# Will this change to a Trainium2 kernel pass its check?

The kernel runs 3 model parts in a row (bertl, olmo1, exaone) on the 8 cores of one Trainium2 chip. It is written with Tile and Bass and kept as a source tree under src/, which a build step joins into one file. The check builds it, runs it in the instruction-level simulator with the race detector on, and compares the outputs with a reference. The source before the change passes.

## The change

~~~diff
--- a/src/bertl/close.py
+++ b/src/bertl/close.py
@@ -1,5 +1,5 @@
 from src.bertl.config import A, B, CHUNKS, EPS, VECTORS
-from src.common import rows, vectors
+from src.common import rows, shares, vectors
 from src.common.base import P
 from src.common.order import after, end
 def run(k, name):
@@ -13,14 +13,9 @@
         nc.tensor.matmul(bank[:, 0 : g.width], t["ident"][:], t[f"b_x1{name}"][:], start=True, stop=False, skip_group_check=True)
         vectors.add(k, bank, t[f"b_vec{name}"][:, VECTORS.index("b_down"), :], g.parts, g.width)
         blocks = g.width // P
-        for b in range(blocks):
-            for r in range(8):
-                for q in range(g.parts):
-                    c = q * blocks + b
-                    ins = nc.tensor.matmul(bank[q * g.tok : (q + 1) * g.tok, b * P : (b + 1) * P], src[c // each][:, r, c % each, :], t["ident"][:], start=False, stop=r == 7, skip_group_check=True)
-                if not r and not b:
-                    k.pe[1].up(ins)
-        pe.up(ins)
+        first, last = shares.add(k, bank, g.tok, range(g.parts), blocks, lambda q, b, r: src[(q * blocks + b) // each][:, r, (q * blocks + b) % each, :], begun=True)
+        k.pe[1].up(first)
+        pe.up(last)
         after(nc.vector, pe)
         rowz = bank[:, 0 : g.width]
         mean, rstd = rows.stats(k, rowz, g, tmp[:], sbank, EPS)
--- a/src/bertl/ffn.py
+++ b/src/bertl/ffn.py
@@ -1,4 +1,5 @@
 from src.bertl.config import A, B, CHUNKS
+from src.common import shares
 from src.common.base import ACT, P
 from src.common.order import end
 def up(k, name, chunk):
@@ -27,27 +28,9 @@
             end(ends, made, *k.bank[0:4])
         end(ends, made, xg, t["b_wup"])
 def down(k, name, chunk):
-    nc, t, g = k.nc, k.t, A if name == "A" else B
-    made, by_ve, by_ac = k.pe[1], k.ve[0], k.ac[1]
-    hid, out, n = t[f"b_hid{name}"], t[f"b_yp{name}{chunk}"], 8 * g.tok
-    blocks = 8 // len(CHUNKS[name])
-    to = out[:].rearrange("p s (b c) -> p s b c", c=g.tok)
-    with k.section(f"b_down{name}{chunk}") as ends:
-        for i in range(blocks):
-            bank, c = k.bank[4 + i % 4], (chunk * blocks + i) * P
-            if i >= 4:
-                nc.tensor.wait_ge(*((by_ve if i % 2 else by_ac).sem, (i - 4) // 2 + 1))
-            for j in range(4):
-                ins = nc.tensor.matmul(bank[:, 0:n], t["b_wdn"][:, j, c : c + P], hid[:, j, :], start=j == 0, stop=j == 3)
-            made.up(ins)
-            src = bank[:, 0:n].rearrange("p (s c) -> p s c", s=8)
-            if i % 2:
-                nc.vector.wait_ge(made.sem, i + 1)
-                by_ve.up(nc.vector.tensor_copy(to[:, :, i, :], src))
-            else:
-                nc.scalar.wait_ge(made.sem, i + 1)
-                by_ac.up(nc.scalar.copy(to[:, :, i, :], src))
-        end(ends, made, t["b_wdn"], hid)
-        end(ends, by_ve, out, k.bank[5], k.bank[7])
-        end(ends, by_ac, out, k.bank[4], k.bank[6])
+    t, g = k.t, A if name == "A" else B
+    n = 8 // len(CHUNKS[name])
+    weights = [[t["b_wdn"][:, j, c * P : (c + 1) * P] for j in range(4)] for c in range(chunk * n, chunk * n + n)]
+    hid = t[f"b_hid{name}"]
+    shares.make(k, f"b_down{name}{chunk}", weights, [hid[:, j, :] for j in range(4)], (t["b_wdn"], hid), t[f"b_yp{name}{chunk}"], g.tok, k.bank[4:8])
 
--- /dev/null
+++ b/src/common/shares.py
@@ -0,0 +1,36 @@
+from src.common.base import P
+from src.common.order import end
+def make(k, name, weights, moving, tensors, out, tok, banks, to=None):
+    nc, n = k.nc, 8 * tok
+    made, by_ve, by_ac = k.pe[2], k.ve[1], k.ac[1]
+    to = out[:].rearrange("p s (b c) -> p s b c", c=tok) if to is None else to
+    with k.section(name) as ends:
+        for i, tiles in enumerate(weights):
+            bank = banks[i % len(banks)]
+            if i >= len(banks):
+                nc.tensor.wait_ge(*((by_ve if i % 2 else by_ac).sem, (i - len(banks)) // 2 + 1))
+            for j, w in enumerate(tiles):
+                ins = nc.tensor.matmul(bank[:, 0:n], w, moving[j], start=j == 0, stop=j == len(tiles) - 1)
+            made.up(ins)
+            src = bank[:, 0:n].rearrange("p (s c) -> p s c", s=8)
+            if i % 2:
+                nc.vector.wait_ge(made.sem, i + 1)
+                by_ve.up(nc.vector.tensor_copy(to[:, :, i, :], src))
+            else:
+                nc.scalar.wait_ge(made.sem, i + 1)
+                by_ac.up(nc.scalar.copy(to[:, :, i, :], src))
+        end(ends, made, *tensors)
+        used = banks[: len(weights)]
+        end(ends, by_ac, out, *used[0::2])
+        if len(weights) > 1:
+            end(ends, by_ve, out, *used[1::2])
+def add(k, bank, tok, parts, blocks, share, begun):
+    first = None
+    for b in range(blocks):
+        for r in range(8):
+            for q in parts:
+                to = bank[q * tok : (q + 1) * tok, b * P : (b + 1) * P]
+                ins = k.nc.tensor.matmul(to, share(q, b, r), k.t["ident"][:], start=not begun and r == 0, stop=r == 7, skip_group_check=True)
+                first = first or ins
+    return first, ins
+
--- a/src/olmo1/close.py
+++ b/src/olmo1/close.py
@@ -1,4 +1,5 @@
-from src.common.base import ALU, P
+from src.common import shares
+from src.common.base import ALU
 from src.common.order import after, end
 from src.olmo1.config import PARTS, part_of
 def target(k, name, part):
@@ -11,12 +12,10 @@
     bank, rows = k.bank[7 if name == "A" else 4], rows_of(parts)
     src = [t[f"o_yg{i}"][:].rearrange("p r (b c) -> p r b c", c=32) for i in range(3)]
     with k.section(f"o_close{name}{parts[0]}") as ends:
-        for b in range(4):
-            for r in range(8):
-                for q in (q for i in parts for q in PARTS[i]):
-                    i, at = part_of(4 * q + b)
-                    ins = nc.tensor.matmul(bank[q * 32 : q * 32 + 32, b * P : (b + 1) * P], src[i][:, r, at, :], t["ident"][:], start=r == 0, stop=r == 7)
-        pe.up(ins)
+        def share(q, b, r):
+            i, at = part_of(4 * q + b)
+            return src[i][:, r, at, :]
+        pe.up(shares.add(k, bank, 32, [q for i in parts for q in PARTS[i]], 4, share, begun=False)[1])
         after(nc.vector, pe)
         ve.up(nc.vector.tensor_tensor(target(k, name, parts[0])[rows, :], bank[rows, :], t[f"o_x1{name}"][rows, :], ALU.add))
         end(ends, pe, *(t[f"o_yg{i}"] for i in parts), t["ident"])
--- a/src/olmo1/ffn.py
+++ b/src/olmo1/ffn.py
@@ -1,3 +1,4 @@
+from src.common import shares
 from src.common.base import ACT, ALU, P
 from src.common.order import after, end
 from src.olmo1.config import part_of
@@ -79,28 +80,9 @@
         if done.n:
             end(ends, done, hid)
 def down(k, name, lo, hi):
-    nc, t = k.nc, k.t
-    made, by_ve, by_ac = k.pe[2], k.ve[1], k.ac[1]
-    hid, out = t["o_hid"], t[f"o_yp{part_of(lo)[0]}"]
-    to = out[:].rearrange("p s (b c) -> p s b c", c=32)
-    with k.section(f"o_down{name}{lo}") as ends:
-        for i, c in enumerate(range(lo, hi)):
-            bank = k.bank[i % 4]
-            if i >= 4:
-                nc.tensor.wait_ge(*((by_ve if i % 2 else by_ac).sem, (i - 4) // 2 + 1))
-            for j in range(8):
-                ins = nc.tensor.matmul(bank[:, 0:256], t[f"o_wd{j}"][:, c * P : (c + 1) * P], hid[:, j, :], start=j == 0, stop=j == 7)
-            made.up(ins)
-            src = bank[:, 0:256].rearrange("p (s c) -> p s c", s=8)
-            if i % 2:
-                nc.vector.wait_ge(made.sem, i + 1)
-                by_ve.up(nc.vector.tensor_copy(to[:, :, part_of(c)[1], :], src))
-            else:
-                nc.scalar.wait_ge(made.sem, i + 1)
-                by_ac.up(nc.scalar.copy(to[:, :, part_of(c)[1], :], src))
-        end(ends, made, hid, *(t[f"o_wd{j}"] for j in range(8)))
-        n = min(hi - lo, 4)
-        if n > 1:
-            end(ends, by_ve, out, *(k.bank[i] for i in range(1, n, 2)))
-        end(ends, by_ac, out, *(k.bank[i] for i in range(0, n, 2)))
+    t, wd = k.t, [k.t[f"o_wd{j}"] for j in range(8)]
+    part, at = part_of(lo)
+    weights = [[w[:, c * P : (c + 1) * P] for w in wd] for c in range(lo, hi)]
+    out = t[f"o_yp{part}"][:].rearrange("p s (b c) -> p s b c", c=32)[:, :, at : at + hi - lo, :]
+    shares.make(k, f"o_down{name}{lo}", weights, [t["o_hid"][:, j, :] for j in range(8)], (t["o_hid"], *wd), t[f"o_yp{part}"], 32, k.bank[0:4], out)
 
--- a/src/schedule.py
+++ b/src/schedule.py
@@ -47,7 +47,7 @@
         o_tables.run(k)
         bridge(k, 3, 10)
         o_loads.projections(k, "qk", gate=(k.pe[0], 1))
-        o_loads.output(k, 0, 4)
+        o_loads.output(k, 0, 4, piece=2048)
         e_loads.past(k, "k", 0, 2)
         b_ffn.up(k, "A", 0)
         b_out.flip(k, "B", B)
~~~

## Review

The diff changes the call o_loads.output(k, 0, 4) in src/schedule.py to pass piece=2048 and moves two down bodies and the matmul loops of two close bodies into src/common/shares.py, with b_down now using k.pe[2] and k.ve[1] instead of k.pe[1] and k.ve[0]. This look starts from the schedule hunk: in what order do the sections and loads run, and does any call share a semaphore in time with b_down?

~~~text
$ cat -n src/schedule.py | sed -n '1,80p'
1	from src.bertl import attend as b_attend, close as b_close, ffn as b_ffn, flip as b_flip, loads as b_loads, out as b_out
2	from src.bertl import plan as b_plan
3	from src.bertl.config import A, B, CHUNKS, GROUPS
4	from src.common import consts
5	from src.common.base import BF
6	from src.common.exchange import gather, meeting, scatter
7	from src.common.first import Stores, to_first
8	from src.common.warm import bridge
9	from src.exaone import attend as e_attend, close as e_close, ffn as e_ffn, keys as e_keys, loads as e_loads, out as e_out
10	from src.exaone import plan as e_plan, qkv as e_qkv
11	from src.olmo1 import attend as o_attend, close as o_close, enter as o_enter, ffn as o_ffn, fold as o_fold, loads as o_loads, out as o_out
12	from src.olmo1 import plan as o_plan, qkv as o_qkv, tables as o_tables
13	from src.olmo1.config import PARTS
14	LIFE = ["start", "b_flip", "b_qkv", "b_attend", "b_out", "b_up", "b_down", "b_close", "o_enter", "o_qkv", "o_attend", "o_out", "e_keys"]
15	LIFE += ["o_ffnA", "o_closeA", "e_qkv", "e_attend", "e_flip", "e_mix", "o_upB", "e_out", "e_norm", "e_ffn", "o_downB", "o_closeB", "e_close", "end"]
16	def place(k, arena):
17	    for table in (consts.table("start", "end"), b_plan.table(), o_plan.table(), e_plan.table()):
18	        arena.place(table, LIFE)
19	def run(k):
20	    k.stores = Stores(k)
21	    bertl(k)
22	    olmo1(k)
23	    group_b(k)
24	def bertl(k):
25	    t = k.t
26	    b_loads.first(k)
27	    consts.make(k.nc, t)
28	    b_loads.vectors(k)
29	    o_loads.first(k)
30	    b_loads.second(k, gate=(k.pe[2], 2))
31	    bridge(k, 7, 14)
32	    b_flip.run(k)
33	    b_attend.run(k)
34	    with meeting(k, [t["b_got"]]) as m:
35	        scatter(m, 0, t["b_got"][:], t["b_mix"][:])
36	    b_out.spread(k, ("g_a", "b_a"))
37	    b_out.residual(k)
38	    bridge(k, 7, 8)
39	    b_out.project(k)
40	    with meeting(k, [t[f"b_xg{c}"] for c in ("A0", "A1", "B0")]) as m:
41	        b_out.norm(k, "A", A)
42	        b_out.flip(k, "A", A)
43	        for i in range(2):
44	            gather(m, i, t[f"b_xgA{i}"][:], t[f"b_x1tA{i}"][:])
45	        b_out.norm(k, "B", B)
46	        b_out.spread(k, ("g_m", "b_m"))
47	        o_tables.run(k)
48	        bridge(k, 3, 10)
49	        o_loads.projections(k, "qk", gate=(k.pe[0], 1))
50	        o_loads.output(k, 0, 4)
51	        e_loads.past(k, "k", 0, 2)
52	        b_ffn.up(k, "A", 0)
53	        b_out.flip(k, "B", B)
54	        gather(m, 2, t["b_xgB0"][:], t["b_x1tB0"][:])
55	        b_ffn.up(k, "A", 1)
56	    with meeting(k, [t[f"b_yg{c}"] for c in ("A0", "A1", "B0")]) as m:
57	        for i, (n, _) in enumerate(GROUPS):
58	            if i:
59	                b_ffn.up(k, n, 0)
60	            for j, c in enumerate(CHUNKS[n]):
61	                b_ffn.down(k, n, j)
62	                scatter(m, 2 * i + j, t[f"b_yg{c}"][:], t[f"b_yp{c}"][:])
63	            o_fold.run(k, "qk"[i])
64	    o_loads.projections(k, "v", gate=(k.pe[1], 1))
65	    e_loads.past(k, "k", 2, 4)
66	    o_loads.output(k, 4, 5)
67	    b_close.run(k, "A")
68	    with meeting(k, [t["o_ng0"], t["o_ng1"]]) as m:
69	        o_enter.run(k)
70	        for c in range(2):
71	            gather(m, c, t[f"o_ng{c}"][:], t[f"o_nt{c}"][:])
72	    o_fold.run(k, "v")
73	    b_close.run(k, "B")
74	    o_enter.residual(k)
75	    bridge(k, 7, 8)
76	def olmo1(k):
77	    t = k.t
78	    o_loads.gain(k)
79	    o_loads.output(k, 5, 16, gate=(k.pe[3], 1))
80	    o_loads.hidden(k, "g", (0, 2, 4, 6), piece=512)
~~~

Lines 49, 50 and 64 of src/schedule.py show the qk projections gated on (k.pe[0], 1), the output load of the hunk with no gate of its own, and the v projections at line 64 gated on (k.pe[1], 1) just after the b_down sections that moved off pe[1]. This look follows gate and piece: how is a gate turned into a wait, and where are pe[1] and pe[2] incremented or waited on?

~~~text
$ grep -rnE 'gate|piece|pe\[[12]\]|ve\[[01]\]' src
src/olmo1/tables.py:5:    pe, ve = k.pe[0], k.ve[0]
src/olmo1/ffn.py:14:def gates_begin(k, name):
src/olmo1/ffn.py:15:    made = k.pe[1]
src/olmo1/ffn.py:16:    with k.section(f"o_gates{name}0") as ends:
src/olmo1/ffn.py:22:def gates(k, name):
src/olmo1/ffn.py:25:    with k.section(f"o_gates{name}1") as ends:
src/olmo1/ffn.py:40:    made, done = k.pe[0], k.ve[0]
src/olmo1/ffn.py:50:def gate_up(k, name, lo, hi):
src/olmo1/ffn.py:52:    made = {"g": k.pe[0], "u": k.pe[1]}
src/olmo1/ffn.py:53:    acted, done = k.ac[0], k.ve[0]
src/olmo1/ffn.py:83:    made, by_ve, by_ac = k.pe[2], k.ve[1], k.ac[1]
src/olmo1/loads.py:10:def projections(k, names, gate=None):
src/olmo1/loads.py:11:    k.stream.feed("o_raw", [(k.t[f"o_raw{n}"], [(k.t[f"o_raw{n}"][:], k.ins[f"olmo1_w_{n}"][:, :].rearrange("(k p) c -> p k c", p=P))]) for n in names], gate=gate)
src/olmo1/loads.py:12:def output(k, lo, hi, gate=None, piece=512):
src/olmo1/loads.py:14:    k.stream.feed(f"o_wo{lo}", [(k.t[f"o_wo{i}"], [(k.t[f"o_wo{i}"][:], wo[i * P : (i + 1) * P, :])]) for i in range(lo, hi)], gate=gate, piece=piece)
src/olmo1/loads.py:15:def hidden(k, n, which, gate=None, piece=2048):
src/olmo1/loads.py:16:    src = k.ins["olmo1_w_gate" if n == "g" else "olmo1_w_up"]
src/olmo1/loads.py:19:    k.stream.feed(f"o_w{n}{which[0]}", list(zip(tiles, parts)), gate=gate, piece=piece)
src/olmo1/loads.py:22:def down(k, gate=None):
src/olmo1/loads.py:24:    k.stream.feed("o_wd", [(k.t[f"o_wd{j}"], [(k.t[f"o_wd{j}"][:], wd[j * P : (j + 1) * P, :])]) for j in range(8)], gate=gate)
src/olmo1/attend.py:11:    mixed, kept, scaled = k.pe[2], k.ac[1], k.ve[3]
src/olmo1/qkv.py:9:    first, turned = k.ve[0], k.ve[1]
src/olmo1/out.py:17:                    k.pe[1].up(ins)
src/main.py:7:COLS = {"bertl": "w_q w_k w_v w_up", "olmo1": "w_q w_k w_v w_gate w_up", "exaone": "w_q w_k w_v w_gate w_up"}
src/bertl/flip.py:11:    flipped, by_ve, by_ac = k.pe[0], k.ve[0], k.ac[0]
src/bertl/close.py:22:                    k.pe[1].up(ins)
src/bertl/ffn.py:31:    made, by_ve, by_ac = k.pe[1], k.ve[0], k.ac[1]
src/bertl/loads.py:14:def second(k, gate):
src/bertl/loads.py:17:    k.stream.feed("b_wo", [(t[f"b_wo{i}"], [(t[f"b_wo{i}"][:], wo[:, 2 * i : 2 * i + 2, :])]) for i in range(4)], gate=gate)
src/schedule.py:30:    b_loads.second(k, gate=(k.pe[2], 2))
src/schedule.py:49:        o_loads.projections(k, "qk", gate=(k.pe[0], 1))
src/schedule.py:64:    o_loads.projections(k, "v", gate=(k.pe[1], 1))
src/schedule.py:79:    o_loads.output(k, 5, 16, gate=(k.pe[3], 1))
src/schedule.py:80:    o_loads.hidden(k, "g", (0, 2, 4, 6), piece=512)
src/schedule.py:91:    o_loads.hidden(k, "g", (1, 3, 5, 7), gate=(k.pe[1], 1), piece=512)
src/schedule.py:100:        o_loads.hidden(k, "u", range(8), gate=(k.pe[1], 1))
src/schedule.py:103:        o_ffn.gates_begin(k, "A")
src/schedule.py:105:        o_ffn.gates(k, "A")
src/schedule.py:137:    o_ffn.gate_up(k, "B", 0, 3)
src/schedule.py:142:    e_loads.past(k, "v", 0, 4, gate=(k.pe[0], 1))
(59 lines in all)
~~~

The result shows gate and piece passed on to k.stream.feed in src/olmo1/loads.py, default piece 512 in output, and src/bertl/close.py line 22 as a pe[1] increment after the q loop; the conversion to a wait was not shown. This look follows stream.feed and section: where are they defined, and which class holds up, sem and the reset of counts?

~~~text
$ grep -rnE 'class |def |stream = |Stream\(|Sem' src/common
src/common/first.py:4:def to_first(k, cc, i, recv, sends):
src/common/first.py:16:class Stores:
src/common/first.py:17:    def __init__(self, k):
src/common/first.py:19:    def put(self, out, src):
src/common/warm.py:3:def fill(k, bank, n):
src/common/warm.py:8:def bridge(k, bank, n):
src/common/arena.py:4:class Arena:
src/common/arena.py:5:    def __init__(self, k, stack):
src/common/arena.py:10:    def place(self, table, life):
src/common/arena.py:19:def _product(shape):
src/common/stream.py:2:class Stream:
src/common/stream.py:3:    def __init__(self, k):
src/common/stream.py:6:    def feed(self, name, loads, queue=None, gate=None, piece=65536):
src/common/order.py:2:class Count:
src/common/order.py:3:    def __init__(self, tc, name):
src/common/order.py:5:    def up(self, ins, by=1):
src/common/order.py:9:class Kit:
src/common/order.py:10:    def __init__(self, tc, ins, outs):
src/common/order.py:17:    def section(self, name):
src/common/order.py:28:def end(ends, count, *tensors, at=None):
src/common/order.py:30:def after(engine, count):
src/common/rows.py:5:class Group:
src/common/rows.py:10:    def mean(self):
src/common/rows.py:12:def stats(k, z, g, tmp, bank, eps):
src/common/rows.py:29:def apply(k, out, z, mean, rstd, gain, bias, scratch):
src/common/rows.py:38:def flip(k, outs, src, banks, width):
src/common/consts.py:19:def table(first, last):
src/common/consts.py:21:def make(nc, t):
src/common/consts.py:22:    def fill(name, value):
src/common/consts.py:24:    def bands(name, steps, value):
src/common/consts.py:27:    def keep(name, pattern, op, value, base=0, mult=1):
src/common/vectors.py:4:def add(k, bank, rows, parts, width):
src/common/vectors.py:6:def spread(k, name, jobs, banks):
src/common/exchange.py:4:def meeting(k, recvs, stream=None):
src/common/exchange.py:7:def scatter(cc, i, recv, send):
src/common/exchange.py:10:def gather(cc, i, recv, send):
src/common/exchange.py:13:def gather_dram(cc, i, recv, send):
src/common/softmax.py:2:class Softmax:
src/common/softmax.py:3:    def __init__(self, k, width, sbank, tbank, p, sm, inv, by_act=()):
src/common/softmax.py:9:    def copied_at(self, u):
(47 lines in all)
~~~

The result places Stream.feed at src/common/stream.py line 6 and Count, Kit, section, end and after in src/common/order.py. This look reads the stream file from the feed call in src/olmo1/loads.py: how does piece split a load, on which queue does it run, and how are its semaphores counted?

~~~text
$ cat -n src/common/stream.py | sed -n '1,30p'
1	RING = 16
2	class Stream:
3	    def __init__(self, k):
4	        self.k, self.i = k, 0
5	        self.sems = [k.tc.alloc_semaphore(f"load{i}") for i in range(RING)]
6	    def feed(self, name, loads, queue=None, gate=None, piece=65536):
7	        nc = self.k.nc
8	        queue = queue or nc.sync
9	        for i in range(0, len(loads), RING):
10	            done = {}
11	            with self.k.tc.tile_critical(name=f"{name}{i}", done=done):
12	                if gate and not i:
13	                    queue.wait_ge(gate[0].sem, gate[0].past + gate[0].n + gate[1])
14	                for tensor, parts in loads[i : i + RING]:
15	                    sem = self.sems[self.i % RING]
16	                    self.i += 1
17	                    for dst, src in parts:
18	                        queue.dma_start(out=dst, in_=src, max_dma_last_dim=piece).then_inc(sem, 16)
19	                    done[sem, 16 * len(parts)] = [tensor[:]]
~~~

The earlier listing puts Count, Kit, section, end and after in src/common/order.py, which is where the semaphores named in shares.make get their counts. This look asks: are counts cleared per section, when, and what does end wait for and release?

~~~text
$ cat -n src/common/order.py | sed -n '1,40p'
1	from contextlib import contextmanager
2	class Count:
3	    def __init__(self, tc, name):
4	        self.sem, self.n, self.past = tc.alloc_semaphore(name), 0, 0
5	    def up(self, ins, by=1):
6	        ins.then_inc(self.sem, by)
7	        self.n += by
8	        return self.n
9	class Kit:
10	    def __init__(self, tc, ins, outs):
11	        self.tc, self.nc, self.ins, self.outs = tc, tc.nc, ins, outs
12	        for name, n in (("pe", 4), ("ac", 4), ("ve", 5), ("po", 3)):
13	            setattr(self, name, [Count(tc, f"{name}{i}") for i in range(n)])
14	        self.counts = [*self.pe, *self.ac, *self.ve, *self.po]
15	        self.t = {}
16	    @contextmanager
17	    def section(self, name):
18	        for c in self.counts:
19	            c.past, c.n = c.past + c.n, 0
20	        ends, done = [], {}
21	        with self.tc.tile_critical(name=name, done=done):
22	            yield ends
23	            for c in self.counts:
24	                if c.n:
25	                    done[c.sem, c.n] = []
26	            for c, n, tensors in ends:
27	                done.setdefault((c.sem, n), []).extend(x[:] for x in tensors)
28	def end(ends, count, *tensors, at=None):
29	    ends.append((count, count.n if at is None else at, tensors))
30	def after(engine, count):
31	    engine.wait_ge(count.sem, count.n)
~~~

Stream.feed takes its wait as past plus n plus the gate count at build time, and each dma_start adds 16 whatever piece is; order.py rolls n into past at each section. Open hazards: the absolute gates on pe[1], counts of pe[2] and ve[1] reached by others, late increment on first, part slices in o_down, the larger piece. This look follows the olmo1 calls in the schedule: which lo, hi pairs, gates and close parts come there?

~~~text
$ cat -n src/schedule.py | sed -n '76,152p'
76	def olmo1(k):
77	    t = k.t
78	    o_loads.gain(k)
79	    o_loads.output(k, 5, 16, gate=(k.pe[3], 1))
80	    o_loads.hidden(k, "g", (0, 2, 4, 6), piece=512)
81	    o_qkv.run(k)
82	    y0 = {n: k.nc.dram_tensor(f"y0{n}", [8, 128, g.width], BF) for n, g in GROUPS}
83	    with meeting(k, list(y0.values()), "first0") as m:
84	        for i, n in enumerate("AB"):
85	            to_first(k, m, i, y0[n][:, :, :], lambda r: [(y0[n][r, :, :], t[f"b_y0{n}"][:])])
86	    o_attend.run(k)
87	    with meeting(k, [t["o_got"]]) as m:
88	        scatter(m, 0, t["o_got"][:].rearrange("p r h c -> p r (h c)"), t["o_mix"][:].rearrange("p s h c -> p s (h c)"))
89	    o_out.spread(k)
90	    bridge(k, 7, 12)
91	    o_loads.hidden(k, "g", (1, 3, 5, 7), gate=(k.pe[1], 1), piece=512)
92	    o_out.project(k)
93	    with meeting(k, [t[f"o_hg{n}{c}"] for n in "AB" for c in range(2)]) as m:
94	        o_out.norm(k, "A")
95	        o_out.flip(k, "A")
96	        for c in range(2):
97	            gather(m, c, t[f"o_hgA{c}"][:], t[f"o_htA{c}"][:])
98	        o_out.norm(k, "B")
99	        e_keys.run(k)
100	        o_loads.hidden(k, "u", range(8), gate=(k.pe[1], 1))
101	        o_loads.down(k)
102	        e_loads.queries(k)
103	        o_ffn.gates_begin(k, "A")
104	        o_out.flip(k, "B")
105	        o_ffn.gates(k, "A")
106	        o_ffn.ups(k, "A")
107	        for c in range(2):
108	            gather(m, 2 + c, t[f"o_hgB{c}"][:], t[f"o_htB{c}"][:])
109	    for n, g in GROUPS:
110	        store_y0(k, g, 256 if n == "A" else 0, t[f"b_y0{n}"], y0[n])
111	    with meeting(k, [t[f"o_yg{i}"] for i in range(3)]) as m:
112	        for i, (lo, hi) in enumerate(((0, 8), (8, 12), (12, 16))):
113	            o_ffn.down(k, "A", lo, hi)
114	            scatter(m, i, t[f"o_yg{i}"][:], t[f"o_yp{i}"][:])
115	def store_y0(k, g, at, own, others):
116	    for q in range(g.parts):
117	        part, col = slice(q * g.tok, (q + 1) * g.tok), slice(q * g.width, (q + 1) * g.width)
118	        k.stores.put(k.outs[0][at : at + g.tok, col], own[part, :])
119	        rest = k.outs[0][at + g.tok : at + 8 * g.tok, col].rearrange("(r i) c -> r i c", i=g.tok)
120	        k.stores.put(rest, others[1:8, part, :])
121	def send_rows(k, m, i, part=None):
122	    name, rows = ("o_allA", slice(0, 128)) if part is None else (f"o_allB{part}", o_close.rows_of((part,)))
123	    to, src = k.t[name], o_close.target(k, "A" if part is None else "B", part)
124	    to_first(k, m, i, to[:], lambda r: [(to[rows, r, :], src[rows, :])])
125	def store_rows(k, name, part=None):
126	    for q in range(4) if part is None else PARTS[part]:
127	        rows = slice(32 * q, 32 * q + 32)
128	        dst = k.outs[1][:, q * 512 : q * 512 + 512].rearrange("(r n i) c -> n i r c", n=2, i=32)["AB".index(name)]
129	        if name == "A":
130	            k.stores.put(dst[:, 0, :], k.t["o_y1A"][rows, :])
131	            k.stores.put(dst[:, 1:8, :], k.t["o_allA"][rows, 1:8, :])
132	        else:
133	            k.stores.put(dst, k.t[f"o_allB{part}"][rows, :, :])
134	def group_b(k):
135	    t = k.t
136	    e_loads.small(k)
137	    o_ffn.gate_up(k, "B", 0, 3)
138	    o_close.run(k, "A", (0, 1, 2))
139	    with meeting(k, [t["e_xg"]], "e") as m:
140	        e_qkv.enter(k)
141	        gather(m, 0, t["e_xg"][:], t["e_xs"][:])
142	    e_loads.past(k, "v", 0, 4, gate=(k.pe[0], 1))
143	    e_loads.tiles(k, "e_wo", "exaone_w_o")
144	    o_ffn.gate_up(k, "B", 3, 6)
145	    e_qkv.run(k)
146	    o_ffn.gate_up(k, "B", 6, 9)
147	    bridge(k, 6, 8)
148	    e_attend.turn(k)
149	    bridge(k, 6, 4)
150	    e_attend.scores(k)
151	    e_loads.tiles(k, "e_wg", "exaone_w_gate")
152	    e_loads.up(k, 0, 3)
~~~

Lines 112 and 113 show o_down for A over (0, 8), (8, 12) and (12, 16), and line 138 closes A over parts (0, 1, 2); down for B was not in these lines. This look follows part_of and the removed import of P in src/olmo1/close.py: are the slots of each lo, hi contiguous, and is P still used in that file?

~~~text
$ grep -rnE 'part_of|PARTS|_ffn\.down\(|close\.py.*\bP\b|, P\b|\bP\)|\* P|close\.run\(' src/olmo1
src/olmo1/config.py:5:PARTS = ((0, 1), (2,), (3,))
src/olmo1/config.py:6:def part_of(block):
src/olmo1/config.py:8:    return i, block - 4 * PARTS[i][0]
src/olmo1/tables.py:1:from src.common.base import ALU, BF, P
src/olmo1/tables.py:11:                ins = nc.tensor.transpose(bank[:, (4 * i + b) * P : (4 * i + b + 1) * P], t[f"o_cs{i}"][:, b, :], t["ident"][:])
src/olmo1/close.py:1:from src.common.base import ALU, P
src/olmo1/close.py:3:from src.olmo1.config import PARTS, part_of
src/olmo1/close.py:7:    return slice(32 * PARTS[parts[0]][0], 32 * PARTS[parts[-1]][-1] + 32)
src/olmo1/close.py:16:                for q in (q for i in parts for q in PARTS[i]):
src/olmo1/close.py:17:                    i, at = part_of(4 * q + b)
src/olmo1/close.py:18:                    ins = nc.tensor.matmul(bank[q * 32 : q * 32 + 32, b * P : (b + 1) * P], src[i][:, r, at, :], t["ident"][:], start=r == 0, stop=r == 7)
src/olmo1/plan.py:2:from src.common.base import BF, F32, P
src/olmo1/plan.py:7:    rows += [(f"o_cs{i}", (179 + i) * KB, (P, 4, P), BF, "start", "b_flip") for i in range(2)]
src/olmo1/plan.py:8:    rows += [("vecs", 181 * KB, (48, P), BF, "start", "b_flip"), ("cols", 205 * KB + 512, (P, 48), F32, "b_flip", "end")]
src/olmo1/ffn.py:1:from src.common.base import ACT, ALU, P
src/olmo1/ffn.py:3:from src.olmo1.config import part_of
src/olmo1/ffn.py:4:TILES = [[(4 * q + 2 * c + b, b * P + q * 32) for q in range(4) for b in range(2)] for c in range(2)]
src/olmo1/ffn.py:7:    w = k.t[f"o_w{n}{kt // 2}"][:, kt % 2, j * P : (j + 1) * P]
src/olmo1/ffn.py:84:    hid, out = t["o_hid"], t[f"o_yp{part_of(lo)[0]}"]
src/olmo1/ffn.py:92:                ins = nc.tensor.matmul(bank[:, 0:256], t[f"o_wd{j}"][:, c * P : (c + 1) * P], hid[:, j, :], start=j == 0, stop=j == 7)
src/olmo1/ffn.py:97:                by_ve.up(nc.vector.tensor_copy(to[:, :, part_of(c)[1], :], src))
src/olmo1/ffn.py:100:                by_ac.up(nc.scalar.copy(to[:, :, part_of(c)[1], :], src))
src/olmo1/loads.py:7:            load(out=t[f"o_cs{i}"][:, :, h * 64 : h * 64 + 64], in_=I[f"olmo1_{n}"][:, :].rearrange("(t p) e -> p t e", p=P))
src/olmo1/loads.py:9:        load(out=t["vecs"][16 * i : 16 * i + 16, :], in_=I[n][:].rearrange("(k p) -> k p", p=P))
src/olmo1/loads.py:11:    k.stream.feed("o_raw", [(k.t[f"o_raw{n}"], [(k.t[f"o_raw{n}"][:], k.ins[f"olmo1_w_{n}"][:, :].rearrange("(k p) c -> p k c", p=P))]) for n in names], gate=gate)
src/olmo1/loads.py:14:    k.stream.feed(f"o_wo{lo}", [(k.t[f"o_wo{i}"], [(k.t[f"o_wo{i}"][:], wo[i * P : (i + 1) * P, :])]) for i in range(lo, hi)], gate=gate, piece=piece)
src/olmo1/loads.py:18:    parts = [[(x[:, j, :], src[(2 * i + j) * P : (2 * i + j + 1) * P, :]) for j in range(2)] for i, x in zip(which, tiles)]
src/olmo1/loads.py:24:    k.stream.feed("o_wd", [(k.t[f"o_wd{j}"], [(k.t[f"o_wd{j}"][:], wd[j * P : (j + 1) * P, :])]) for j in range(8)], gate=gate)
src/olmo1/attend.py:1:from src.common.base import ALU, P
src/olmo1/attend.py:7:    return (u + 1) * P
src/olmo1/attend.py:18:            nc.tensor.matmul(to[:, 0:m], t[f"o_q{h}"][:, u * P : m], t[f"o_k{h}"][:, 0:m], start=True, stop=False)
src/olmo1/attend.py:19:            ins = nc.tensor.matmul(to[:, u * P : m], t["ident"][:], t["causal"][:], start=False, stop=True)
src/olmo1/attend.py:25:                ins = nc.tensor.matmul(po[h][:, u * P : (u + 1) * P], t["o_v"][:, j, h * P : (h + 1) * P], t["o_pT"][:, u % 2, h, j * P : (j + 1) * P], start=j == 0, stop=j == u)
src/olmo1/attend.py:39:                ins = soft.spread(ro[h][:, u * P : (u + 1) * P], u, h)
src/olmo1/attend.py:45:            soft.copy(u, t["o_pT"][:, u % 2, :, 0 : width(u)].rearrange("p h (j c) -> p h j c", c=P))
~~~

This look follows then_inc from Count.up in src/common/order.py, since first now takes its increment after later matmuls: where does the library define then_inc and tile_critical, and is there any rule on a late then_inc, a truth value of an instruction, or max_dma_last_dim?

~~~text
$ grep -rnE 'def then_inc|def tile_critical|def wait_ge|max_dma_last_dim|__bool__|__len__|already.*(inc|update)' lib/concourse
(library or docs, not printed)
~~~

config.py line 5 and line 8 put blocks 0 to 7, 8 to 11 and 12 to 15 in consecutive slots from 0, so the o_down slices for A match; P showed in close.py only on the replaced lines. The library grep pointed to then_inc at bass_core_rust.pyi line 123 and tile_critical at tile_rust.pyi line 849. This look asks: how does a critical treat semaphore counts and done?

~~~text
$ cat -n lib/concourse/tile_rust.pyi | sed -n '845,904p'
(library or docs, not printed)
~~~

The library grep pointed to then_inc at bass_core_rust.pyi line 123, which Count.up in order.py calls; in the changed b_close it is called on the first matmul of shares.add, after later matmuls were issued. This look asks: what does the stub say of the instruction object, of a late increment, and of its truth value?

~~~text
$ cat -n lib/concourse/bass_core_rust.pyi | sed -n '95,154p'
(library or docs, not printed)
~~~

The stub lines looked at give tile_critical a done map, say nothing of resets or of a late then_inc, and BassInstruction has no __bool__ or __len__, so first stays the first matmul. The rebasing of counts and the larger piece are still open, among others. This look follows done and max_dma_last_dim from feed and section into the pages: do counts continue or clear?

~~~text
$ grep -rnE 'tile_critical|done=|`done`|max_dma_last_dim|then_inc.*(after|later|last)|semaphore.*(relative|reset|clear|from zero|rebase)' docs
(library or docs, not printed)
~~~

This look reads the whole of src/bertl/close.py, the hunk that calls shares.add with begun=True: which tensors and semaphores stand around the loops, does pe differ from pe[1], and do other uses of the removed names or of first and last remain?

~~~text
$ cat -n src/bertl/close.py | sed -n '1,60p'
1	from src.bertl.config import A, B, CHUNKS, EPS, VECTORS
2	from src.common import rows, vectors
3	from src.common.base import P
4	from src.common.order import after, end
5	def run(k, name):
6	    nc, t, g = k.nc, k.t, A if name == "A" else B
7	    ve, pe = k.ve[3], k.pe[3]
8	    bank, sbank = (k.bank[i] for i in ((0, 1) if name == "A" else (3, 4)))
9	    z, y0, tmp = (t[f"b_{n}{name}"] for n in ("z", "y0", "st"))
10	    parts = [t[f"b_yg{c}"] for c in CHUNKS[name]]
11	    src, each = [x[:].rearrange("p r (b c) -> p r b c", c=g.tok) for x in parts], 8 // len(parts)
12	    with k.section(f"b_close{name}") as ends:
13	        nc.tensor.matmul(bank[:, 0 : g.width], t["ident"][:], t[f"b_x1{name}"][:], start=True, stop=False, skip_group_check=True)
14	        vectors.add(k, bank, t[f"b_vec{name}"][:, VECTORS.index("b_down"), :], g.parts, g.width)
15	        blocks = g.width // P
16	        for b in range(blocks):
17	            for r in range(8):
18	                for q in range(g.parts):
19	                    c = q * blocks + b
20	                    ins = nc.tensor.matmul(bank[q * g.tok : (q + 1) * g.tok, b * P : (b + 1) * P], src[c // each][:, r, c % each, :], t["ident"][:], start=False, stop=r == 7, skip_group_check=True)
21	                if not r and not b:
22	                    k.pe[1].up(ins)
23	        pe.up(ins)
24	        after(nc.vector, pe)
25	        rowz = bank[:, 0 : g.width]
26	        mean, rstd = rows.stats(k, rowz, g, tmp[:], sbank, EPS)
27	        rows.apply(k, y0[:], rowz, mean, rstd, t[f"b_g_m{name}"][:], t[f"b_b_m{name}"][:], z[:])
28	        end(ends, ve, z, y0, tmp, bank, sbank, t[f"b_g_m{name}"], t[f"b_b_m{name}"], t["eps5"])
29	        end(ends, pe, *parts, t["ident"], t[g.mean], t[f"b_x1{name}"], t[f"b_vec{name}"], t[f"sel{g.parts}"])
30	        end(ends, k.po[2], t["half"])
~~~

The docs grep pointed to docs/trainium-docs/programming-models/02-tile.md, whose line 147 says values in a done map count from section entry and sections may share a semaphore. Line 7 of src/bertl/close.py gives pe[3], apart from pe[1]. The docs lines did not show a rule on a late then_inc or on piece size. Does the changed kernel pass the check with those two points open?

## Verdict

1. The change moves the down and close loops into shares.py, shifts b_down from pe[1] and ve[0] to pe[2] and ve[1], moves the pe[1] increment of b_close to the first matmul of shares.add, and passes piece=2048.
2. Counts: order.py lines 18 to 27 list each used count in done, and the Tile page lets sections share listed semaphores from entry. Before and after, b_down waits inside its section on i + 1. Other aliases of pe[2] and ve[1] were not all read.
3. Gate: stream.py line 13 waits for past plus n plus 1, so removing b_down from pe[1] lowers the target along with the total. b_close A at line 67 still adds the next traced increment. The old one followed the q loop at b = 0, r = 0; the new one is on the first matmul of that loop. Whether o_raw v memory depends on that was not read.
4. Banks: b_down keeps 4 to 7 and the even and odd split; for o_down the ends match.
5. Slots: the calls for B were not read.
6. Piece: stream.py lines 17 to 19 add 16 per dma_start whatever piece is. The effect on the schedule stays open.
7. The late then_inc weighs most: bass_core_rust.pyi lines 112 to 125 state no ban and define no truth value, so it likely works, but it stays open.

Forecast: passes.

## The check

~~~text
tile_stack_bertl_olmo1_exaone.py: 42 modules, 1688 lines
Relative error of output 0 in the simulator: 3.507e-03
Relative error of output 1 in the simulator: 6.203e-03
Relative error of output 2 in the simulator: 9.229e-03
1 passed
~~~

## What the pass rests on

The result printed 1 passed, so the changed kernel passes, with outputs 0, 1 and 2 at relative errors 3.507e-03, 6.203e-03 and 9.229e-03; that does not show which wait carries it. The new function shares.make reuses each PSUM bank after len(banks) blocks behind one wait on by_ve or by_ac. Does the check fail by a data race when just that wait is removed?

In shares.make the tensor engine writes block i into banks[i % len(banks)], and the wait on by_ac or by_ve keeps it from writing until the scalar or vector copy of block i - len(banks) has read that bank. b_down B has 8 // len(CHUNKS["B"]) = 8 blocks and o_down A covers (0, 8), both over four banks. The wait on made orders the copy after the matmul, not the next matmul after the copy. Without the bank wait, a later matmul should write a bank that a copy may still read, and the race detector should name a RaceCondition.

~~~diff
--- a/src/common/shares.py
+++ b/src/common/shares.py
@@ -7,8 +7,6 @@
     with k.section(name) as ends:
         for i, tiles in enumerate(weights):
             bank = banks[i % len(banks)]
-            if i >= len(banks):
-                nc.tensor.wait_ge(*((by_ve if i % 2 else by_ac).sem, (i - len(banks)) // 2 + 1))
             for j, w in enumerate(tiles):
                 ins = nc.tensor.matmul(bank[:, 0:n], w, moving[j], start=j == 0, stop=j == len(tiles) - 1)
             made.up(ins)
~~~

The build should succeed and the simulator run should stop with a RaceCondition between a matmul write and a scalar or vector copy on one PSUM bank, likely in b_downB, the first section with more blocks than banks.

~~~text
tile_stack_bertl_olmo1_exaone.py: 42 modules, 1686 lines
E   concourse.bass_interp.WorkerRaceCondition: Worker process crashed during simulation: 2 (exit code 1), 3 (exit code 1), 4 (exit code 1)
E   Worker 2 raised bass_rust.PsumBankConflict: PSUM bank conflict (core 1): PE WRITE(bank4) and the earlier Activation READ(bank4) both use PSUM bank 4, partitions 0-31, and nothing orders them: the earlier instruction is Activation instruction #53 and engine PE is only synchronized with Activation instructions through #52. Two engines may not access one 2048-byte PSUM bank within the same 32-partition quadrant at the same time, reads included and whether or not their bytes overlap (here partitions 0-127 on Activation and 0-127 on PE): the bank is one single-ported RAM per partition and the hardware does not arbitrate. On trn2 the NEFF runs to completion and NRT reports TRAINIUM_NC_ERROR_TYPE_PSUM_COLLISION (NRT_EXEC_COMPLETED_WITH_ERR, code 1004), a colliding read can return corrupted data and a colliding Activation or DVE write is mostly dropped; measured for every pairing of a PE write, an Activation read or write and a DVE read or write in one block, clean across quadrants and across banks. Order the two with a semaphore wait, or put them on different banks. (neuron-cc's schedul
E   Prior Instruction I-1306 : ACT TensorCopy wait:S[ac1]>=9 out=[dt.bfloat16@timed_kernel/b_ypB0_176_set:[[2048, 128], [256, 8], [1, 32]]] in=[dt.float32@bank4_set:[[512, 128], [1, 256]]]  update:S[ac1]++1 layer=timed_kernel
E   Current Instruction I-1325 :  PE Matmult out=[dt.float32@bank4_set:[[512, 128], [1, 256]]] in=[dt.bfloat16@timed_kernel/b_hidB_162_set:[[1024, 128], [1, 256]], dt.bfloat16@timed_kernel/b_wdn_155_set+512:[[4096, 128], [1, 128]]] start_tensor_calc=True stop_tensor_calc=False tile_size=(128, 128) tile_position=(0, 0)  layer=timed_kernel
E   Prior READ AP: PhysicalAccessPattern(ap=[[512, 128], [1, 256]], offset=0, dtype=dt.float32, dynamic_ap_info=None, memref='bank4', memsetref='bank4_set', shape_register=None, bass_ap=None)
E   Current WRITE AP: PhysicalAccessPattern(ap=[[512, 128], [1, 256]], offset=0, dtype=dt.float32, dynamic_ap_info=None, memref='bank4', memsetref='bank4_set', shape_register=None, bass_ap=None)
E   Prior Instruction Traceback:
E     File "test_sim_stack_bertl_olmo1_exaone.py", line 1161, in test_tile_stack_bertl_olmo1_exaone
E       _rtest()
E     File "test_sim_stack_bertl_olmo1_exaone.py", line 867, in test_tile_stack_bertl_olmo1_exaone
E       _ret = tile_stack_bertl_olmo1_exaone_kernel(tc, ins, outs)
E     File "src/main.py:22, in tile_stack_bertl_olmo1_exaone_kernel
E       schedule__run(k)
E     File "src/schedule.py:21, in schedule__run
E       schedule__bertl(k)
E     File "src/schedule.py:61, in schedule__bertl
E       bertl_ffn__down(k, n, j)
E     File "src/bertl/ffn.py:35, in bertl_ffn__down
E       common_shares__make(k, f"b_down{name}{chunk}", weights, [hid[:, j, :] for j in range(4)], (t["b_wdn"], hid), t[f"b_yp{name}{chunk}"], g.tok, k.bank[4:8])
E     File "src/common/shares.py:19, in common_shares__make
E       by_ac.up(nc.scalar.copy(to[:, :, i, :], src))
E   Current Instruction Traceback:
E     File "test_sim_stack_bertl_olmo1_exaone.py", line 1161, in test_tile_stack_bertl_olmo1_exaone
E       _rtest()
E     File "test_sim_stack_bertl_olmo1_exaone.py", line 867, in test_tile_stack_bertl_olmo1_exaone
E       _ret = tile_stack_bertl_olmo1_exaone_kernel(tc, ins, outs)
E     File "src/main.py:22, in tile_stack_bertl_olmo1_exaone_kernel
E       schedule__run(k)
E     File "src/schedule.py:21, in schedule__run
E       schedule__bertl(k)
E     File "src/schedule.py:61, in schedule__bertl
E       bertl_ffn__down(k, n, j)
E     File "src/bertl/ffn.py:35, in bertl_ffn__down
E       common_shares__make(k, f"b_down{name}{chunk}", weights, [hid[:, j, :] for j in range(4)], (t["b_wdn"], hid), t[f"b_yp{name}{chunk}"], g.tok, k.bank[4:8])
E     File "src/common/shares.py:11, in common_shares__make
E       ins = nc.tensor.matmul(bank[:, 0:n], w, moving[j], start=j == 0, stop=j == len(tiles) - 1)
E   (The other workers' errors are in this exception's `raised`, and on stderr.)
1 failed
~~~

## Why

In src/common/shares.py, the changed kernel keeps a tensor-engine wait on by_ac or by_ve before a matmul reuses a PSUM bank, as src/bertl/ffn.py and src/olmo1/ffn.py had. With that wait the check passed. With it removed, the run ended in WorkerRaceCondition: worker 2 raised PsumBankConflict in b_down B, where a matmul wrote bank 4 while nothing ordered it after the scalar copy from that bank into b_ypB0. The runs do not isolate the move to pe[2] and ve[1], the earlier pe[1] increment in b_close, or piece=2048; nor do the printed lines show o_down failing without the wait. The pattern: b_down B held where a wait on the copy count preceded each reuse of a bank, and failed where that wait was removed.

Read before the verdict: src/schedule.py:1-80, src/common/stream.py:1-30, src/common/order.py:1-40, src/schedule.py:76-152, lib/concourse/tile_rust.pyi:845-904, lib/concourse/bass_core_rust.pyi:95-154, src/bertl/close.py:1-60.
